# Will this change to a Trainium2 kernel pass its check?

The kernel runs 3 model parts in a row (vith, stable3, phimoe) on the 8 cores of one Trainium2 chip. It is written with Tile and Bass and kept as a source tree under src/, which a build step joins into one file. The check builds it, runs it in the instruction-level simulator with the race detector on, and compares the outputs with a reference. The source before the change passes.

## The change

~~~diff
--- a/src/common/consts.py
+++ b/src/common/consts.py
@@ -11,9 +11,6 @@
         nc.vector.memset(self.filler[:], 0.0)
         self.ones = pool.tile([P, P], BF16, name="ones")
         nc.gpsimd.memset(self.ones[:], 1.0)
-        self.row0 = pool.tile([P, P], BF16, name="row0")
-        nc.gpsimd.memset(self.row0[:], 0.0)
-        nc.gpsimd.memset(self.row0[0:1, :], 1.0)
         self.power = pool.tile([P, 1], F32, name="power")
         nc.gpsimd.memset(self.power[:], -0.5)
         self.mask_q = self._mask(cx, "mask_q", -1, 1)
--- a/src/common/exchange.py
+++ b/src/common/exchange.py
@@ -1,4 +1,4 @@
-from src.common.base import EVERYONE
+from src.common.base import EVERYONE, ROWS
 class Round:
     def __init__(self, cx, bufs, name):
         self.bufs = bufs
@@ -6,13 +6,17 @@
         self.block = cx.tc.collective(replica_groups=EVERYONE, shared_outs=outs, sems=len(outs), stream=name)
         self.cc = self.block.__enter__()
         self.sems = dict(zip(bufs, self.cc.sems))
-    def push(self, name, in_, out=None, **form):
-        inc = self.cc.remote_dma_broadcast_einops(self.bufs[name] if out is None else out, in_, remote_sem=self.sems[name], **form)
+    def _push(self, name, moves, form, pattern, sizes):
+        inc = 0
+        for out, in_ in moves:
+            inc += self.cc.remote_dma_broadcast_einops(out, in_, remote_sem=self.sems[name], sizes=sizes, **{form: pattern})
         self.cc.wait_inc(self.sems[name], inc, acquire=[self.bufs[name]])
-    def gather(self, name, in_, pattern, out=None, **sizes):
-        self.push(name, in_, out, repeat=pattern, sizes=sizes)
-    def deal(self, name, part, blocks, width):
-        self.push(name, part, rearrange="R (S j) (u c) -> S (u j) R c", sizes=dict(u=blocks, c=width))
+    def gather(self, name, moves, pattern, **sizes):
+        self._push(name, moves, "repeat", pattern, sizes)
+    def deal(self, name, part, rows, width):
+        buf = self.bufs[name]
+        moves = [(buf[b * rows : (b + 1) * rows], part[:, :, b * width : (b + 1) * width]) for b in range(buf.shape[0] // rows)]
+        self._push(name, moves, "rearrange", "R (S j) t c -> S (t j) R c", dict(c=width, t=rows // ROWS))
     def close(self):
         self.block.__exit__(None, None, None)
 
--- a/src/common/rows.py
+++ b/src/common/rows.py
@@ -1,28 +1,24 @@
-from src.common.base import ALU, BF16, F32, P, ROWS, spans
+from src.common.base import ALU, BF16, F32, P, spans
 class Blocks:
-    def __init__(self, cx, blocks, name):
+    def __init__(self, cx, blocks, rows, name):
         nc = cx.nc
-        self.n, tiles = blocks, P // (blocks * ROWS)
-        n = tiles * ROWS
-        e = cx.keep.tile([n, tiles, blocks, ROWS], BF16, name=f"{name}_e")
-        src = cx.c.ident[:n, :n].rearrange("p (t j) -> p t j", j=ROWS)
+        self.n, self.rows, self.all = blocks, rows, blocks * rows
+        e = cx.work.tile([rows, blocks, rows], BF16, name=f"{name}_e", tag="setup_e", bufs=1)
         for b in range(blocks):
-            nc.vector.tensor_copy(out=e[:, :, b, :], in_=src)
+            nc.vector.tensor_copy(out=e[:, b, :], in_=cx.c.ident[:rows, :rows])
         ps = cx.ps_m.tile([P, 512], F32, name="mm", tag="mm")
-        flat = e[:].rearrange("p t b j -> p (t b j)")
-        nc.tensor.matmul(ps[:, :P], flat, flat, start=True, stop=True)
-        self.avg = cx.keep.tile([P, P], F32, name=f"{name}_avg")
-        nc.vector.tensor_scalar(out=self.avg[:], in0=ps[:, :P], scalar1=1.0 / blocks, scalar2=None, op0=ALU.mult)
-        sel = cx.keep.tile([blocks, tiles, blocks, ROWS], BF16, name=f"{name}_sel")
-        one = cx.c.ident[:blocks, :blocks].unsqueeze(2).to_broadcast([blocks, blocks, ROWS])
-        for t in range(tiles):
-            nc.vector.tensor_copy(out=sel[:, t, :, :], in_=one)
-        self.sel = sel[:].rearrange("b t c j -> b (t c j)")
+        flat = e[:].rearrange("p b r -> p (b r)")
+        nc.tensor.matmul(ps[: self.all, : self.all], flat, flat, start=True, stop=True)
+        self.avg = cx.keep.tile([self.all, self.all], F32, name=f"{name}_avg")
+        nc.vector.tensor_scalar(out=self.avg[:], in0=ps[: self.all, : self.all], scalar1=1.0 / blocks, scalar2=None, op0=ALU.mult)
+        sel = cx.keep.tile([blocks, blocks, rows], BF16, name=f"{name}_sel")
+        nc.vector.tensor_copy(out=sel[:], in_=cx.c.ident[:blocks, :blocks].unsqueeze(2).to_broadcast([blocks, blocks, rows]))
+        self.sel = sel[:].rearrange("b c r -> b (c r)")
     def spread(self, cx, vec, out, width):
         for a, b in spans(width):
             ps = cx.ps_t.tile([P, 512], F32, name="tp", tag="tp")
-            cx.nc.tensor.matmul(ps[:, : b - a], self.sel, vec[:, a:b], start=True, stop=True)
-            cx.nc.scalar.copy(out=out[:, a:b], in_=ps[:, : b - a])
+            cx.nc.tensor.matmul(ps[: self.all, : b - a], self.sel, vec[:, a:b], start=True, stop=True)
+            cx.nc.scalar.copy(out=out[: self.all, a:b], in_=ps[: self.all, : b - a])
 def summed(cx, ps, got, rows, a, b, extra, moved=()):
     nc = cx.nc
     terms = [(m, x, c, d) for m, x, c, d in moved]
@@ -31,8 +27,8 @@
         terms.append((one[:rows, :rows], t, 0, b - a))
     for i, (m, x, c, d) in enumerate(terms):
         nc.tensor.matmul(ps[:rows, c:d], m, x, start=i == 0, stop=i == len(terms) - 1)
-def row_stats(cx, pieces, rows, blocks, eps, name):
-    nc, pool = cx.nc, cx.work
+def row_stats(cx, pieces, blocks, eps, name):
+    nc, pool, rows = cx.nc, cx.work, blocks.all
     st = pool.tile([P, 4, 6], F32, name=f"{name}_st", tag="ln_st")
     for i, x in enumerate(pieces):
         nc.vector.bn_stats(out=st[:rows, i, :], in_=x)
@@ -41,7 +37,7 @@
     nc.vector.scalar_tensor_tensor(out=mv[:rows, 1:2], in0=mv[:rows, 0:1], scalar=mv[:rows, 0:1], in1=mv[:rows, 1:2], op0=ALU.mult, op1=ALU.add)
     yield
     ps = cx.ps_t.tile([P, 512], F32, name="tp", tag="tp")
-    nc.tensor.matmul(ps[:rows, :2], blocks.avg[:rows, :rows], mv[:rows, :], start=True, stop=True)
+    nc.tensor.matmul(ps[:rows, :2], blocks.avg[:], mv[:rows, :], start=True, stop=True)
     all_ = pool.tile([P, 2], F32, name=f"{name}_all", tag="ln_all")
     nc.vector.tensor_scalar(out=all_[:rows, :], in0=ps[:rows, :2], scalar1=0.0, scalar2=None, op0=ALU.add)
     rs = pool.tile([P, 1], F32, name=f"{name}_rs", tag="ln_rs", bufs=3)
@@ -60,36 +56,30 @@
         at = c.stop
     nc.vector.scalar_tensor_tensor(out=h[:rows, :width], in0=t[:rows, :width], scalar=rs[:rows, 0:1], in1=bias[:rows, :width], op0=ALU.mult, op1=ALU.add)
     return h
-def turned(cx, h, rows, blocks, width, out):
-    nc = cx.nc
-    nb = width // P
-    tiles = rows // (blocks * ROWS)
+def turned(cx, h, blocks, width, out):
+    nc, nb, n = cx.nc, width // P, blocks.rows
     ps = cx.ps_t.tile([P, 8, P], BF16, name="tp", tag="tp")
     for i in range(nb):
-        nc.tensor.transpose(out=ps[:, i, :rows], in_=h[:rows, i * P : (i + 1) * P], identity=cx.c.ident[:rows, :rows])
-    for b in range(blocks):
-        src = ps[:, :nb, :rows].rearrange("p i (t b j) -> p b i t j", t=tiles, b=blocks)[:, b]
-        dst = out[:, b * nb : (b + 1) * nb, :].rearrange("p i (t j) -> p i t j", t=tiles)
-        (nc.vector.tensor_copy if b % 2 else nc.scalar.copy)(out=dst, in_=src)
+        nc.tensor.transpose(out=ps[:, i, : blocks.all], in_=h[: blocks.all, i * P : (i + 1) * P], identity=cx.c.ident[: blocks.all, : blocks.all])
+    for b in range(blocks.n):
+        (nc.vector.tensor_copy if b % 2 else nc.scalar.copy)(out=out[:, b * nb : (b + 1) * nb, :], in_=ps[:, :nb, b * n : (b + 1) * n])
 class Picks:
-    def __init__(self, cx, pairs, few, many, name):
-        nc = cx.nc
-        tiles = P // (many * ROWS)
-        n = tiles * ROWS
-        src = cx.c.ident[:n, :n].rearrange("p (t j) -> p t j", j=ROWS)
+    def __init__(self, cx, pairs, few, pitch, many, name):
+        nc, n = cx.nc, P // many
+        src = cx.c.ident[:n, :n]
         side = []
-        for blocks in (few, many):
-            e = cx.work.tile([n, blocks, tiles, blocks, ROWS], BF16, name=f"{name}_{blocks}", tag=f"{name}_{blocks}", bufs=1)
-            nc.gpsimd.memset(e[:], 0.0)
+        for blocks, step in ((few, pitch), (many, n)):
+            e = cx.work.tile([n, blocks, blocks, step], BF16, name=f"{name}_{blocks}", tag=f"setup_{blocks}", bufs=1)
+            nc.vector.memset(e[:], 0.0)
             for b in range(blocks):
-                nc.gpsimd.tensor_copy(out=e[:, b, :, b, :], in_=src)
+                nc.vector.tensor_copy(out=e[:, b, b, :n], in_=src)
             side.append(e)
-        self.rows = tiles * few * ROWS
+        self.rows = few * pitch
         self.m = cx.arena.tile(name)
         self.at = {p: i for i, p in enumerate(pairs)}
         for p, i in self.at.items():
             ps = cx.ps_t.tile([P, 512], F32, name="tp", tag="tp")
-            l, r = (side[x][:, p[x]].rearrange("p t b j -> p (t b j)") for x in range(2))
+            l, r = (side[x][:, p[x]].rearrange("p b r -> p (b r)") for x in range(2))
             nc.tensor.matmul(ps[: self.rows, :P], l, r, start=True, stop=True)
             nc.vector.tensor_copy(out=self.m[: self.rows, i, :], in_=ps[: self.rows, :P])
     def __getitem__(self, pair):
--- a/src/main.py
+++ b/src/main.py
@@ -1,6 +1,6 @@
 from src.common.base import ALL_AXES
 from src.schedule import Program
-ROWS_SPLIT = ("vith_w_o", "vith_w_down", "stable3_w_o")
+ROWS_SPLIT = ("vith_w_down", "stable3_w_o")
 COLS_SPLIT = ("vith_w_q", "vith_w_k", "vith_w_v", "vith_w_up", "stable3_w_q", "stable3_w_k", "stable3_w_v", "phimoe_gates")
 VECS_SPLIT = ("vith_b_q", "vith_b_k", "vith_b_v", "vith_b_up")
 EXPERTS_SPLIT = ("phimoe_w_gate", "phimoe_w_up", "phimoe_w_down")
--- a/src/memory.py
+++ b/src/memory.py
@@ -9,11 +9,12 @@
     "v_wqkv": ((P, 3, 10, 160), BF16, 0, 0),
     "v_bias": ((P, 3, 160), BF16, 0, 0),
     "s_bias": ((P, 3, 320), BF16, 2, 11),
+    "s_b32": ((P, 20, 32), BF16, 2, 3),
     "mixT0": ((P, 3, P), BF16, 0, 13),
     "mixT1": ((P, 3, P), BF16, 0, 13),
     "v_qkT": ((P, 4, 768), BF16, 0, 1),
     "v_v": ((P, 6, 2, 81), BF16, 0, 1),
-    "v_wo": ((P, 2, 1280), BF16, 0, 1),
+    "v_wo": ((P, 10, 1280), BF16, 0, 4),
     "v_up": ((P, 10, 640), BF16, 0, 7),
     "v_down": ((P, 5, 1280), BF16, 0, 7),
     "s_w": ((P, 3, 10, 320), BF16, 1, 11),
@@ -21,7 +22,8 @@
     "s_wo": ((P, 3, 2560), BF16, 5, 13),
     "s_qkT": ((P, 8, 512), BF16, 7, 13),
     "s_v": ((P, 4, 4, 81), BF16, 7, 13),
-    "s_pick": ((64, 8, P), BF16, 0, 15),
+    "s_pickA": ((64, 8, P), BF16, 0, 13),
+    "s_pickB": ((P, 8, P), BF16, 0, 15),
     "p_g_m": ((P, 512), BF16, 8, 13),
     "p_b_m": ((P, 512), BF16, 8, 13),
     "p_gspread": ((P, 3, 2, P), BF16, 8, 15),
@@ -36,13 +38,13 @@
 for g, n, own, rows, mlp, end, deal, over in (("A", 2, 64, 2, 4, 4, 4, 6), ("B", 4, 128, 4, 5, 7, 7, 9)):
     PLAN |= {
         f"v_own{g}": ((own, 640), BF16, 0, rows),
-        f"v_part{g}": ((P, n, 1280), BF16, 1, rows),
-        f"v_goto{g}": ((own, 8, 640), BF16, 0, rows),
+        f"v_mix{g}": ((P, n, 2, 80), BF16, 1, rows),
+        f"v_goto{g}": ((own // 2, 8, 160), BF16, 0, rows),
         f"v_x1{g}": ((own, 640), F32, rows, over),
         f"v_h{g}": ((P, 10, n * 16), BF16, rows, mlp),
         f"v_hT{g}": ((P, 8, 10, n * 16), BF16, 0, end),
         f"v_hid{g}": ((P, 5, n, P), BF16, mlp, end),
-        f"v_part2{g}": ((P, n, 1280), BF16, mlp, end + 1),
+        f"v_part{g}": ((P, n, 1280), BF16, mlp, end + 1),
         f"v_gotm{g}": ((own, 8, 640), BF16, 0 if g == "A" else 5, over),
         f"v_y{g}": ((own, 640), BF16, over, END),
     }
--- a/src/phimoe/rows.py
+++ b/src/phimoe/rows.py
@@ -2,7 +2,7 @@
 from src.common.base import F32, P
 from src.phimoe import config as C
 def norm(cx, y1, acc, t, avg):
-    for stats in rows.row_stats(cx, [acc], P, avg, C.EPS, "p_m"):
+    for stats in rows.row_stats(cx, [acc], avg, C.EPS, "p_m"):
         if not stats:
             yield
     yield rows.scaled(cx, [y1[:]], *stats, P, t["g_m"], t["b_m"], C.BLOCK, "p_m")
--- a/src/schedule.py
+++ b/src/schedule.py
@@ -19,7 +19,7 @@
         self.A = cx.arena = Arena(cx, PLAN, LIMIT)
         self.stream = Stream(cx)
         self.x1, self.y0 = {}, {}
-        self.y1, self.part, self.buf, self.round = {}, {}, {}, None
+        self.y1, self.buf, self.round = {}, {}, None
     def start(self):
         cx, A = self.cx, self.A
         xs = [A.tile(f"v_x{t}") for t in range(V.TILES)]
@@ -29,8 +29,10 @@
         cx.pid_rows = bass.ds(cx.nc.sync.partition_id() * ROWS, ROWS)
         self.own = {g: v_weights.own_rows(cx, g) for g in V.GROUPS}
         self.vh = Heads(cx, "v", V.HEADS, V.TILES, V.SCALE, False)
-        self.avg2, self.avg4 = Blocks(cx, 2, "avg2"), Blocks(cx, 4, "avg4")
-        self.picks = Picks(cx, list(dict.fromkeys((p[0], p[1]) for p in S.PIECES + S.TAILS)), 2, 4, "s_pick")
+        self.blocks = {g: Blocks(cx, V.BLOCKS, n, f"v_{g}") for g, n in V.ROWS_OF.items()}
+        self.blocks4 = Blocks(cx, S.BLOCKS, P // S.BLOCKS, "s")
+        pairs = list(dict.fromkeys((p[0], p[1]) for p in S.PIECES + S.TAILS))
+        self.picks = {g: Picks(cx, pairs, V.BLOCKS, n, S.BLOCKS, f"s_pick{g}") for g, n in V.ROWS_OF.items()}
         self.turn = Turned(cx)
         self.open("v_gotoA", "v_gotoB", "v_hTA", "v_hTB", "v_gotmA")
         warm(cx, 24)
@@ -42,32 +44,33 @@
         for n in names:
             self.buf[n] = self.cx.dram(f"{n}_all", [CORES, *OUT[n]], BF16) if n in OUT else self.A.tile(n)
         self.round = Round(self.cx, {n: self.buf[n][tuple(slice(None) for _ in self.buf[n].shape)] for n in names}, names[0])
-    def deal_vith(self, name, g):
-        self.round.deal(f"v_got{name}{g}", self.part[g][:].rearrange("p t c -> p (t c)"), 2 * len(V.GROUPS[g]), V.BLOCK)
     def vith_attention(self):
         cx = self.cx
-        self.part = {g: self.A.tile(f"v_part{g}") for g in V.GROUPS}
-        return v_attention.steps(cx, self.vh, self.turn, self.vt["wo"], self.part, lambda g: self.deal_vith("o", g))
+        mix = {g: self.A.tile(f"v_mix{g}") for g in V.GROUPS}
+        def deal(g):
+            self.round.deal(f"v_goto{g}", mix[g][:].rearrange("p t h e -> p t (h e)"), V.ROWS_OF[g], V.COLS)
+        return v_attention.steps(cx, self.vh, mix, deal)
     def vith_rows(self, g):
         cx = self.cx
-        for out in v_rows.attention_out(cx, g, self.buf[f"v_goto{g}"], self.own[g], self.vt, self.avg2):
+        for out in v_rows.attention_out(cx, g, self.buf[f"v_goto{g}"], self.own[g], self.vt, self.blocks[g]):
             yield
         self.x1[g], h = out
         mine = self.A.tile(f"v_h{g}")
-        turned(cx, h, V.ROWS_OF[g], V.BLOCKS, V.BLOCK, mine)
-        self.round.gather(f"v_hT{g}", mine[:], "R p k n -> S p R k n")
+        turned(cx, h, self.blocks[g], V.BLOCK, mine)
+        self.round.gather(f"v_hT{g}", [(self.buf[f"v_hT{g}"][:], mine[:])], "R p k n -> S p R k n")
         yield
     def vith_mlp(self, g):
-        self.part[g] = self.A.tile(f"v_part2{g}")
-        yield from v_mlp.steps(self.cx, g, self.buf[f"v_hT{g}"], self.vt, self.part[g])
-        self.deal_vith("m", g)
+        part = self.A.tile(f"v_part{g}")
+        yield from v_mlp.steps(self.cx, g, self.buf[f"v_hT{g}"], self.vt, part)
+        self.round.deal(f"v_gotm{g}", part[:], V.ROWS_OF[g], V.BLOCK)
     def hand_over(self, g):
         cx = self.cx
-        self.y0[g], pieces = v_rows.layer_out(cx, g, self.buf[f"v_gotm{g}"], self.x1[g], self.vt, self.avg2)
-        for x in s_rows.norm(cx, self.y0[g], pieces, 64, self.avg2):
+        self.y0[g], pieces = v_rows.layer_out(cx, g, self.buf[f"v_gotm{g}"], self.x1[g], self.vt, self.blocks[g])
+        for x in s_rows.norm(cx, self.y0[g], pieces, self.blocks[g]):
             yield
-        out = self.buf[f"s_x{g}"][:].rearrange("p t (b c) -> p (t b) c", b=2)
-        self.round.gather(f"s_x{g}", x[:64, :], "R (u j) c -> S (R j) u c", out, j=ROWS)
+        buf, n = self.buf[f"s_x{g}"], V.ROWS_OF[g]
+        moves = [(buf[:, :, b * V.BLOCK : (b + 1) * V.BLOCK], x[b * n : b * n + 32, :]) for b in range(V.BLOCKS)]
+        self.round.gather(f"s_x{g}", moves, "R (t j) c -> S (R j) t c", t=2)
         yield
     def stable3_qkv(self, g):
         return s_qkv.steps(self.cx, self.sh, g, self.buf[f"s_x{g}"], self.st, self.st["bias"])
@@ -75,41 +78,42 @@
         cx, A = self.cx, self.A
         part, tail = A.tile(f"s_part{g}"), A.tile(f"s_tail{g}")
         yield from s_attention.steps(cx, self.sh, self.turn, g, self.st["wo"], part, tail)
-        self.round.deal(f"s_got{g}", part[:].rearrange("p t c -> p (t c)"), 8, S.NB)
-        self.round.deal(f"s_gott{g}", tail[:].rearrange("p t c -> p (t c)"), 8, S.LB)
+        self.round.deal(f"s_got{g}", part[:], 32, S.NB)
+        self.round.deal(f"s_gott{g}", tail[:], 32, S.LB)
     def stable3_out(self, g):
-        self.y1[g] = s_rows.layer_out(self.cx, g, self.buf[f"s_got{g}"], self.buf[f"s_gott{g}"], self.y0[g], self.picks)
+        self.y1[g] = s_rows.layer_out(self.cx, g, self.buf[f"s_got{g}"], self.buf[f"s_gott{g}"], self.y0[g], self.picks[g])
         yield
     def experts_norm(self):
         cx = self.cx
         yield from self.stable3_out("A")
         y, _, acc = self.y1["A"]
-        for h in p_rows.norm(cx, y, acc, self.pt, self.avg4):
+        for h in p_rows.norm(cx, y, acc, self.pt, self.blocks4):
             yield
         mine = self.A.tile("p_h")
-        turned(cx, h, P, M.BLOCKS, M.BLOCK, mine)
-        self.round.gather("p_hT", mine[:], "R p k n -> S p R k n")
+        turned(cx, h, self.blocks4, M.BLOCK, mine)
+        self.round.gather("p_hT", [(self.buf["p_hT"][:], mine[:])], "R p k n -> S p R k n")
         yield
     def experts(self):
         cx, A = self.cx, self.A
         hid, part = A.tile("p_hid"), A.tile("p_part")
         yield from experts.hidden(cx, self.buf["p_hT"], self.pt, self.gates, hid)
         yield from experts.down(cx, hid, self.pt, part)
-        self.round.deal("p_got", part[:].rearrange("p t c -> p (t c)"), 8, M.BLOCK)
+        self.round.deal("p_got", part[:], 32, M.BLOCK)
         self.y2 = p_rows.layer_out(cx, self.buf["p_got"], self.y1["A"][0])
-    def send(self, rows, n, out, tiles, blocks, width, first, name):
-        cx = self.cx
-        all_ = self.buf[name]
-        self.round.gather(name, rows[:n, :], "R n c -> S R n c")
+    def send(self, rows, n, out, tiles, width, first, name):
+        cx, all_ = self.cx, self.buf[name]
+        self.round.gather(name, [(all_[:, :, :], rows[:])], "R n c -> S R n c")
         o = cx.outs[out].rearrange("(t r j) c -> t r j c", r=CORES, j=ROWS)
-        for i, t in enumerate(tiles):
-            for b in range(blocks):
-                at = (i * blocks + b) * ROWS
+        for b in range(all_.shape[1] // n):
+            for i, t in enumerate(tiles):
+                at = b * n + i * ROWS
                 cx.nc.sync.dma_start(out=o[t, :, :, first + b * width : first + (b + 1) * width], in_=all_[:, at : at + ROWS, :])
+    def send_vith(self, g):
+        self.send(self.y0[g], V.ROWS_OF[g], 0, V.GROUPS[g], V.BLOCK, 0, f"y0{g}")
     def send_stable3(self, g):
         y, z, _ = self.y1[g]
-        self.send(y, P, 1, S.GROUPS[g], 4, S.NB, 0, f"y1{g}")
-        self.send(z, P, 1, S.GROUPS[g], 4, S.LB, S.NEXT, f"z1{g}")
+        self.send(y, 32, 1, S.GROUPS[g], S.NB, 0, f"y1{g}")
+        self.send(z, 32, 1, S.GROUPS[g], S.LB, S.NEXT, f"z1{g}")
     def second_layer(self):
         self.sh = Heads(self.cx, "s", S.HEADS, S.TILES, S.SCALE, True)
     def third_layer(self):
@@ -117,7 +121,7 @@
         self.pt, loads = p_weights.loads(cx)
         self.stream.load(loads + p_weights.expert_loads(cx, self.pt, 0))
     def spread_third(self):
-        p_weights.spread_vectors(self.cx, self.pt, self.avg4)
+        p_weights.spread_vectors(self.cx, self.pt, self.blocks4)
         self.gates = p_weights.spread_gates(self.cx, self.pt["gates"])
     def run(self):
         cx = self.cx
@@ -129,7 +133,7 @@
         self.start()
         self.st, loads = s_weights.loads(cx)
         load(loads)
-        v_weights.spread_vectors(cx, self.vt, self.avg2)
+        v_weights.spread_vectors(cx, self.vt, self.blocks["B"])
         weave(self.vith_attention())
         bias = s_weights.bias_row(cx, self.st)
         weave(bias, {-1: [self.vith_rows("A")]})
@@ -147,9 +151,9 @@
         run(qkv)
         weave(self.stable3_attention("B"), {2: [self.experts_norm()]})
         load(p_weights.down_loads(cx, self.pt))
-        weave(self.experts(), {1: [lambda: self.send(self.y0["A"], 64, 0, V.GROUPS["A"], 2, V.BLOCK, 0, "y0A")],
-            2: [self.stable3_out("B")], 3: [lambda: self.send(self.y0["B"], 128, 0, V.GROUPS["B"], 2, V.BLOCK, 0, "y0B")],
+        weave(self.experts(), {1: [lambda: self.send_vith("A")],
+            2: [self.stable3_out("B")], 3: [lambda: self.send_vith("B")],
             4: [lambda: self.send_stable3("A")], 6: [lambda: self.send_stable3("B")]})
-        self.send(self.y2, P, 2, (0, 1), 4, M.BLOCK, 0, "y2")
+        self.send(self.y2, 32, 2, (0, 1), M.BLOCK, 0, "y2")
         self.round.close()
 
--- a/src/stable3/qkv.py
+++ b/src/stable3/qkv.py
@@ -30,7 +30,7 @@
                 at += b - a
                 for k in range(C.NK):
                     nc.tensor.matmul(out, xT[i][:, k, :], w[:, j, k, a:b], start=k == 0, stop=False)
-                nc.tensor.matmul(out, cx.c.row0[:], bias[:, j, a:b], start=False, stop=True)
+                nc.tensor.matmul(out, cx.c.ones[:], bias[:, j, a:b], start=False, stop=True)
         cos, sin = t["cos"][:, tiles[i], :], t["sin"][:, tiles[i], :]
         turned(cx, nat[i], ps[:, 0, :480].rearrange("p (h e) -> p h e", e=80), 0, 6, cos, sin)
         turned(cx, nat[i], ps[:, 1, :160].rearrange("p (h e) -> p h e", e=80), 6, 2, cos, sin)
--- a/src/stable3/rows.py
+++ b/src/stable3/rows.py
@@ -1,13 +1,14 @@
 from src.common import rows
 from src.common.base import ALU, BF16, F32, P
 from src.stable3 import config as C
-def norm(cx, y0, pieces, n, avg):
-    for stats in rows.row_stats(cx, [p[:n] for p in pieces], n, avg, C.EPS, "s_a"):
+def norm(cx, y0, pieces, blocks):
+    for stats in rows.row_stats(cx, pieces, blocks, C.EPS, "s_a"):
         if not stats:
             yield
     mean, rs = stats
+    n = blocks.all
     x = cx.work.tile([P, 640], BF16, name="s_x", bufs=1)
-    cx.nc.vector.tensor_scalar(out=x[:n, :], in0=y0[:n, :], scalar1=mean[:n, 0:1], scalar2=rs[:n, 0:1], op0=ALU.subtract, op1=ALU.mult)
+    cx.nc.vector.tensor_scalar(out=x[:n, :], in0=y0[:], scalar1=mean[:n, 0:1], scalar2=rs[:n, 0:1], op0=ALU.subtract, op1=ALU.mult)
     yield x
 def layer_out(cx, group, got, tail, y0, picks):
     nc = cx.nc
--- a/src/stable3/weights.py
+++ b/src/stable3/weights.py
@@ -19,14 +19,17 @@
     return [(wo, wo[:n, k, :], cx.ins["stable3_w_o"][k * P : k * P + n, :]) for k, n in enumerate(C.WIDTHS)]
 def bias_row(cx, t):
     nc = cx.nc
-    t["bias"] = cx.arena.tile("s_bias")
-    nc.gpsimd.memset(t["bias"][:], 0.0)
+    bias = t["bias"] = cx.arena.tile("s_bias")
+    terms = [(x, h, k) for h, x in enumerate(("w", "low")) for k in range(C.NK)]
+    vec = cx.arena.tile("s_b32")
+    nc.gpsimd.memset(vec[:], 0.0)
+    nc.gpsimd.tensor_copy(out=vec[:, :, 0:1], in_=t["b_a"][:].rearrange("p h (k o) -> p (h k) o", o=1))
     for i in range(3):
         ps = cx.ps_m.tile([P, 512], F32, name="mm", tag="mm")
-        for k in range(C.NK):
-            for h, x in enumerate(("w", "low")):
-                nc.tensor.matmul(ps[0:1, : C.COLS], t["b_a"][:, h, k : k + 1], t[x][:, i, k, :], start=k == 0 and h == 0, stop=k == C.NK - 1 and h == 1)
-        nc.scalar.copy(out=t["bias"][0:1, i, :], in_=ps[0:1, : C.COLS])
+        for n, (x, h, k) in enumerate(terms):
+            g = n % 4
+            nc.tensor.matmul(ps[32 * g : 32 * g + 32, : C.COLS], vec[:, h * C.NK + k, :], t[x][:, i, k, :], start=n < 4, stop=n >= len(terms) - 4)
+        nc.scalar.copy(out=bias[:, i, :], in_=ps[:, : C.COLS])
         yield i
 def fold(cx, t):
     nc, w, low, g = cx.nc, t["w"], t["low"], t["g_a"]
--- a/src/vith/attention.py
+++ b/src/vith/attention.py
@@ -1,23 +1,15 @@
 from src.common.attention import Unit
 from src.common.base import BF16, P
-from src.common.matmul import wide_rows
 from src.common.order import pipeline
 from src.vith import config as C
-def steps(cx, hs, turn, wo, parts, finished):
+def steps(cx, hs, mixes, finished):
     units, ends = [], {}
     for g, tiles in C.GROUPS.items():
         for i in range(0, len(tiles), 2):
-            mix = cx.work.tile([P, 2, C.HEADS, 80], BF16, name="v_mix", tag="mix", bufs=3)
-            units += [Unit(hs, tiles[i : i + 2], [h], mix) for h in range(C.HEADS)]
-            ends[len(units) - 1] = g, i, i + 2 == len(tiles)
-    def share(u):
-        if u not in ends:
-            return
-        g, i, last = ends[u]
-        lhs = [turn(units[u].mix, j, (128, 32)) for j in range(2)]
-        for j in range(2):
-            wide_rows(cx, lhs[j], lambda k, a, b: wo[:, k, a:b], C.WIDTH, lambda a, b: parts[g][:, i + j, a:b], j)
-        if last:
-            finished(g)
-    return pipeline(len(units), (0, lambda u: units[u].scores()), (1, lambda u: units[u].lift()), (2, lambda u: units[u].blend()), (3, share), (1, lambda u: units[u].weights()))
+            units += [Unit(hs, tiles[i : i + 2], [h], mixes[g][:, i : i + 2]) for h in range(C.HEADS)]
+        ends[len(units) - 1] = g
+    def end(u):
+        if u in ends:
+            finished(ends[u])
+    return pipeline(len(units), (0, lambda u: units[u].scores()), (1, lambda u: units[u].lift()), (2, lambda u: units[u].blend()), (2, end), (1, lambda u: units[u].weights()))
 
--- a/src/vith/config.py
+++ b/src/vith/config.py
@@ -9,5 +9,5 @@
 EPS = 1e-6
 SCALE = 0.111803399
 GROUPS = {"A": (2, 3), "B": (4, 5, 0, 1)}
-ROWS_OF = {"A": 64, "B": 128}
+ROWS_OF = {"A": 32, "B": 64}
 
--- a/src/vith/qkv.py
+++ b/src/vith/qkv.py
@@ -17,7 +17,7 @@
         out = ps[:, : 3 * C.COLS].rearrange("p (i n) -> p i n", i=3)
         for k in range(C.NK):
             nc.tensor.matmul(out, hT[t][:, k, :], w[:, :, k, :], start=k == 0, stop=False)
-        nc.tensor.matmul(out, cx.c.row0[:], bias[:], start=False, stop=True)
+        nc.tensor.matmul(out, cx.c.ones[:], bias[:], start=False, stop=True)
         nat[t] = cx.work.tile([P, 2 * C.HEADS, 80], BF16, name="v_nat")
         nc.scalar.copy(out=nat[t][:].rearrange("p h e -> p (h e)"), in_=ps[:, : 2 * C.COLS])
         nc.scalar.copy(out=hs.v[:, t, :, :80], in_=ps[:, 2 * C.COLS : 3 * C.COLS].rearrange("p (h e) -> p h e", h=C.HEADS))
--- a/src/vith/rows.py
+++ b/src/vith/rows.py
@@ -1,30 +1,44 @@
 from src.common import rows
-from src.common.base import F32, P, spans
+from src.common.base import BF16, F32, P, spans
 from src.vith import config as C
 HALF = 320
 def attention_out(cx, group, got, own, t, blocks):
     nc, n = cx.nc, C.ROWS_OF[group]
+    tp = cx.ps_t.tile([P, 16, 64], BF16, name="tp", tag="tp")
+    flat = got[:].rearrange("r s c -> r (s c)")
+    for k in range(C.NK):
+        nc.tensor.transpose(out=tp[:, k, :n], in_=flat[:, k * P : (k + 1) * P], identity=cx.c.ident[:n, :n])
+    mT = cx.work.tile([P, C.NK, 64], BF16, name="v_mT", bufs=1)
+    nc.vector.tensor_copy(out=mT[:, :5, :n], in_=tp[:, :5, :n])
+    nc.scalar.copy(out=mT[:, 5:, :n], in_=tp[:, 5 : C.NK, :n])
     x1 = cx.arena.tile(f"v_x1{group}")
     ps = cx.ps_s.tile([P, 2, 512], F32, name="sc", tag="sc")
     pieces = []
     for i, (a, b) in enumerate(spans(C.BLOCK, HALF)):
-        bias = [(blocks.sel[:, :n], t["b_o"][:, a:b], 0, b - a)]
-        rows.summed(cx, ps[:, i, :], got, n, a, b, [own], bias)
-        pieces.append(ps[:n, i, : b - a])
-        nc.scalar.copy(out=x1[:n, a:b], in_=pieces[-1])
-    for stats in rows.row_stats(cx, pieces, n, blocks, C.EPS, "v_m"):
+        out = ps[: blocks.all, i, : b - a]
+        terms = [(cx.c.ident[: blocks.all], [own[:, a:b]] * C.BLOCKS), (blocks.sel, [t["b_o"][:, a:b]] * C.BLOCKS)]
+        terms += [(mT[:, k, :n], [t["wo"][:, k, x * C.BLOCK + a : x * C.BLOCK + b] for x in range(C.BLOCKS)]) for k in range(C.NK)]
+        for k, (lhs, rhs) in enumerate(terms):
+            for x in range(C.BLOCKS):
+                part = slice(x * n, (x + 1) * n)
+                nc.tensor.matmul(out[part], lhs[:, part] if k < 2 else lhs, rhs[x], start=k == 0, stop=k == len(terms) - 1)
+        pieces.append(out)
+        nc.scalar.copy(out=x1[:, a:b], in_=out)
+        if i == 0:
+            yield
+    for stats in rows.row_stats(cx, pieces, blocks, C.EPS, "v_m"):
         if not stats:
             yield
-    yield x1, rows.scaled(cx, [x1[:n, :]], *stats, n, t["g_m"], t["b_m"], C.BLOCK, "v_m")
+    yield x1, rows.scaled(cx, [x1[:]], *stats, blocks.all, t["g_m"], t["b_m"], C.BLOCK, "v_m")
 def layer_out(cx, group, got, x1, t, blocks):
-    nc, n = cx.nc, C.ROWS_OF[group]
+    nc, n = cx.nc, blocks.all
     y = cx.arena.tile(f"v_y{group}")
     ps = cx.ps_s.tile([P, 2, 512], F32, name="sc", tag="sc")
     pieces = []
     for i, (a, b) in enumerate(spans(C.BLOCK, HALF)):
-        bias = [(blocks.sel[:, :n], t["b_down"][:, a:b], 0, b - a)]
+        bias = [(blocks.sel, t["b_down"][:, a:b], 0, b - a)]
         rows.summed(cx, ps[:, i, :], got, n, a, b, [x1], bias)
         pieces.append(ps[:n, i, : b - a])
-        nc.scalar.copy(out=y[:n, a:b], in_=pieces[-1])
+        nc.scalar.copy(out=y[:, a:b], in_=pieces[-1])
     return y, pieces
 
--- a/src/vith/weights.py
+++ b/src/vith/weights.py
@@ -33,12 +33,8 @@
     ins, t = cx.ins, {}
     for n in ("wo", "up", "down"):
         t[n] = cx.arena.tile(f"v_{n}")
-    nc = cx.nc
-    nc.gpsimd.memset(t["wo"][32:64, 1, :], 0.0)
-    nc.gpsimd.memset(t["wo"][64:, 1, :], 0.0)
     t["b_up"] = cx.keep.tile([P, C.NM], BF16, name="v_b_up")
-    w_o = ins["vith_w_o"]
-    loads = [(t["wo"], t["wo"][:, 0, :], w_o[0:P, :]), (t["wo"], t["wo"][: C.COLS - P, 1, :], w_o[P:, :])]
+    loads = [(t["wo"], t["wo"][:], ins["vith_w_o"].rearrange("(k p) n -> p k n", p=P))]
     for n in ("b_o", "g_m", "b_m", "b_down"):
         t[n] = cx.keep.tile([C.BLOCKS, C.BLOCK], BF16, name=f"v_{n}_row")
         loads.append((t[n], t[n][:], ins[f"vith_{n}"].rearrange("(b c) -> b c", b=C.BLOCKS)))
@@ -51,12 +47,12 @@
         row, t[n] = t[n], cx.arena.tile(f"v_{n}")
         blocks.spread(cx, row, t[n], C.BLOCK)
 def own_rows(cx, group):
-    tiles = C.GROUPS[group]
+    tiles, n = C.GROUPS[group], C.ROWS_OF[group]
     x = cx.arena.tile(f"v_own{group}")
     src = cx.ins["vith_x"].rearrange("(t p) (b c) -> t b p c", p=P, b=C.BLOCKS)
-    for i, t in enumerate(tiles):
-        for b in range(C.BLOCKS):
-            at = (i * C.BLOCKS + b) * ROWS
+    for b in range(C.BLOCKS):
+        for i, t in enumerate(tiles):
+            at = b * n + i * ROWS
             cx.nc.sync.dma_start(out=x[at : at + ROWS, :], in_=src[t, b, cx.pid_rows, :])
     return x
 
~~~

## Review

The change touches the exchange, row layouts, memory plan, attention output and bias matmuls. What does start() in src/schedule.py open and run, and which deal and gather calls follow it?

~~~text
$ cat -n src/schedule.py | sed -n '1,80p'
1	import concourse.bass as bass
2	from src.common.arena import Arena
3	from src.common.attention import Heads, Turned
4	from src.common.base import BF16, CORES, P, ROWS
5	from src.common.context import Context
6	from src.common.exchange import Round
7	from src.common.matmul import warm
8	from src.common.order import chain, run, some, weave
9	from src.common.rows import Blocks, Picks, turned
10	from src.common.stream import Stream
11	from src.memory import LIMIT, PLAN
12	from src.phimoe import config as M, experts, rows as p_rows, weights as p_weights
13	from src.stable3 import attention as s_attention, config as S, qkv as s_qkv, rows as s_rows, weights as s_weights
14	from src.vith import attention as v_attention, config as V, mlp as v_mlp, qkv as v_qkv, rows as v_rows, weights as v_weights
15	OUT = {"y0A": (64, V.BLOCK), "y0B": (P, V.BLOCK), "y1A": (P, S.NB), "z1A": (P, S.LB), "y1B": (P, S.NB), "z1B": (P, S.LB), "y2": (P, M.BLOCK)}
16	class Program:
17	    def __init__(self, tc, ins, outs):
18	        cx = self.cx = Context(tc, ins, outs)
19	        self.A = cx.arena = Arena(cx, PLAN, LIMIT)
20	        self.stream = Stream(cx)
21	        self.x1, self.y0 = {}, {}
22	        self.y1, self.part, self.buf, self.round = {}, {}, {}, None
23	    def start(self):
24	        cx, A = self.cx, self.A
25	        xs = [A.tile(f"v_x{t}") for t in range(V.TILES)]
26	        first, loads = v_weights.first_loads(cx, xs)
27	        self.vt, rest = v_weights.rest_loads(cx)
28	        self.stream.load(loads + rest)
29	        cx.pid_rows = bass.ds(cx.nc.sync.partition_id() * ROWS, ROWS)
30	        self.own = {g: v_weights.own_rows(cx, g) for g in V.GROUPS}
31	        self.vh = Heads(cx, "v", V.HEADS, V.TILES, V.SCALE, False)
32	        self.avg2, self.avg4 = Blocks(cx, 2, "avg2"), Blocks(cx, 4, "avg4")
33	        self.picks = Picks(cx, list(dict.fromkeys((p[0], p[1]) for p in S.PIECES + S.TAILS)), 2, 4, "s_pick")
34	        self.turn = Turned(cx)
35	        self.open("v_gotoA", "v_gotoB", "v_hTA", "v_hTB", "v_gotmA")
36	        warm(cx, 24)
37	        w, bias = v_weights.fold_qkv(cx, first)
38	        run(v_qkv.steps(cx, self.vh, w, bias, xs))
39	    def open(self, *names):
40	        if self.round:
41	            self.round.close()
42	        for n in names:
43	            self.buf[n] = self.cx.dram(f"{n}_all", [CORES, *OUT[n]], BF16) if n in OUT else self.A.tile(n)
44	        self.round = Round(self.cx, {n: self.buf[n][tuple(slice(None) for _ in self.buf[n].shape)] for n in names}, names[0])
45	    def deal_vith(self, name, g):
46	        self.round.deal(f"v_got{name}{g}", self.part[g][:].rearrange("p t c -> p (t c)"), 2 * len(V.GROUPS[g]), V.BLOCK)
47	    def vith_attention(self):
48	        cx = self.cx
49	        self.part = {g: self.A.tile(f"v_part{g}") for g in V.GROUPS}
50	        return v_attention.steps(cx, self.vh, self.turn, self.vt["wo"], self.part, lambda g: self.deal_vith("o", g))
51	    def vith_rows(self, g):
52	        cx = self.cx
53	        for out in v_rows.attention_out(cx, g, self.buf[f"v_goto{g}"], self.own[g], self.vt, self.avg2):
54	            yield
55	        self.x1[g], h = out
56	        mine = self.A.tile(f"v_h{g}")
57	        turned(cx, h, V.ROWS_OF[g], V.BLOCKS, V.BLOCK, mine)
58	        self.round.gather(f"v_hT{g}", mine[:], "R p k n -> S p R k n")
59	        yield
60	    def vith_mlp(self, g):
61	        self.part[g] = self.A.tile(f"v_part2{g}")
62	        yield from v_mlp.steps(self.cx, g, self.buf[f"v_hT{g}"], self.vt, self.part[g])
63	        self.deal_vith("m", g)
64	    def hand_over(self, g):
65	        cx = self.cx
66	        self.y0[g], pieces = v_rows.layer_out(cx, g, self.buf[f"v_gotm{g}"], self.x1[g], self.vt, self.avg2)
67	        for x in s_rows.norm(cx, self.y0[g], pieces, 64, self.avg2):
68	            yield
69	        out = self.buf[f"s_x{g}"][:].rearrange("p t (b c) -> p (t b) c", b=2)
70	        self.round.gather(f"s_x{g}", x[:64, :], "R (u j) c -> S (R j) u c", out, j=ROWS)
71	        yield
72	    def stable3_qkv(self, g):
73	        return s_qkv.steps(self.cx, self.sh, g, self.buf[f"s_x{g}"], self.st, self.st["bias"])
74	    def stable3_attention(self, g):
75	        cx, A = self.cx, self.A
76	        part, tail = A.tile(f"s_part{g}"), A.tile(f"s_tail{g}")
77	        yield from s_attention.steps(cx, self.sh, self.turn, g, self.st["wo"], part, tail)
78	        self.round.deal(f"s_got{g}", part[:].rearrange("p t c -> p (t c)"), 8, S.NB)
79	        self.round.deal(f"s_gott{g}", tail[:].rearrange("p t c -> p (t c)"), 8, S.LB)
80	    def stable3_out(self, g):
~~~

Those lines showed start(), whose five-buffer round is opened before the fold, and several deal and gather calls; the run order lies below line 80. In which order are the steps woven, and where are rounds closed and reopened?

~~~text
$ cat -n src/schedule.py | sed -n '80,154p'
80	    def stable3_out(self, g):
81	        self.y1[g] = s_rows.layer_out(self.cx, g, self.buf[f"s_got{g}"], self.buf[f"s_gott{g}"], self.y0[g], self.picks)
82	        yield
83	    def experts_norm(self):
84	        cx = self.cx
85	        yield from self.stable3_out("A")
86	        y, _, acc = self.y1["A"]
87	        for h in p_rows.norm(cx, y, acc, self.pt, self.avg4):
88	            yield
89	        mine = self.A.tile("p_h")
90	        turned(cx, h, P, M.BLOCKS, M.BLOCK, mine)
91	        self.round.gather("p_hT", mine[:], "R p k n -> S p R k n")
92	        yield
93	    def experts(self):
94	        cx, A = self.cx, self.A
95	        hid, part = A.tile("p_hid"), A.tile("p_part")
96	        yield from experts.hidden(cx, self.buf["p_hT"], self.pt, self.gates, hid)
97	        yield from experts.down(cx, hid, self.pt, part)
98	        self.round.deal("p_got", part[:].rearrange("p t c -> p (t c)"), 8, M.BLOCK)
99	        self.y2 = p_rows.layer_out(cx, self.buf["p_got"], self.y1["A"][0])
100	    def send(self, rows, n, out, tiles, blocks, width, first, name):
101	        cx = self.cx
102	        all_ = self.buf[name]
103	        self.round.gather(name, rows[:n, :], "R n c -> S R n c")
104	        o = cx.outs[out].rearrange("(t r j) c -> t r j c", r=CORES, j=ROWS)
105	        for i, t in enumerate(tiles):
106	            for b in range(blocks):
107	                at = (i * blocks + b) * ROWS
108	                cx.nc.sync.dma_start(out=o[t, :, :, first + b * width : first + (b + 1) * width], in_=all_[:, at : at + ROWS, :])
109	    def send_stable3(self, g):
110	        y, z, _ = self.y1[g]
111	        self.send(y, P, 1, S.GROUPS[g], 4, S.NB, 0, f"y1{g}")
112	        self.send(z, P, 1, S.GROUPS[g], 4, S.LB, S.NEXT, f"z1{g}")
113	    def second_layer(self):
114	        self.sh = Heads(self.cx, "s", S.HEADS, S.TILES, S.SCALE, True)
115	    def third_layer(self):
116	        cx = self.cx
117	        self.pt, loads = p_weights.loads(cx)
118	        self.stream.load(loads + p_weights.expert_loads(cx, self.pt, 0))
119	    def spread_third(self):
120	        p_weights.spread_vectors(self.cx, self.pt, self.avg4)
121	        self.gates = p_weights.spread_gates(self.cx, self.pt["gates"])
122	    def run(self):
123	        cx = self.cx
124	        with cx.tc.manual_schedule():
125	            self.order()
126	        cx.close()
127	    def order(self):
128	        cx, load = self.cx, self.stream.load
129	        self.start()
130	        self.st, loads = s_weights.loads(cx)
131	        load(loads)
132	        v_weights.spread_vectors(cx, self.vt, self.avg2)
133	        weave(self.vith_attention())
134	        bias = s_weights.bias_row(cx, self.st)
135	        weave(bias, {-1: [self.vith_rows("A")]})
136	        fold = s_weights.fold(cx, self.st)
137	        weave(self.vith_mlp("A"), {0: [fold], 2: [self.vith_rows("B")]})
138	        self.open("s_xA", "v_gotmB", "s_xB")
139	        load(s_weights.out_loads(cx, self.st))
140	        weave(self.vith_mlp("B"), {2: [self.hand_over("A")], 6: [self.second_layer]})
141	        self.third_layer()
142	        weave(self.stable3_qkv("A"), {2: [self.hand_over("B")], 3: [self.spread_third]})
143	        self.open("s_gotA", "s_gottA", "p_hT", "s_gotB", "s_gottB", "p_got", *OUT)
144	        qkv = self.stable3_qkv("B")
145	        weave(self.stable3_attention("A"), {0: [some(qkv, 2)]})
146	        load(p_weights.expert_loads(cx, self.pt, 1))
147	        run(qkv)
148	        weave(self.stable3_attention("B"), {2: [self.experts_norm()]})
149	        load(p_weights.down_loads(cx, self.pt))
150	        weave(self.experts(), {1: [lambda: self.send(self.y0["A"], 64, 0, V.GROUPS["A"], 2, V.BLOCK, 0, "y0A")],
151	            2: [self.stable3_out("B")], 3: [lambda: self.send(self.y0["B"], 128, 0, V.GROUPS["B"], 2, V.BLOCK, 0, "y0B")],
152	            4: [lambda: self.send_stable3("A")], 6: [lambda: self.send_stable3("B")]})
153	        self.send(self.y2, P, 2, (0, 1), 4, M.BLOCK, 0, "y2")
154	        self.round.close()
~~~

The order was shown: round one closes after vith_mlp A and vith_rows B, and v_weights.spread_vectors runs once, with blocks B in the change (64 rows a block, A has 32). New hazard: A reading g_m and b_m laid out for B. Which vectors does src/vith/weights.py spread, and how are wo and b_o loaded?

~~~text
$ cat -n src/vith/weights.py | sed -n '1,61p'
1	from src.common.base import ALU, BF16, F32, P, ROWS
2	from src.vith import config as C
3	def first_loads(cx, xs):
4	    ins, t = cx.ins, {}
5	    t["g_a"] = cx.keep.tile([P, C.NK], BF16, name="v_g_a")
6	    t["b_a"] = cx.keep.tile([P, C.NK], BF16, name="v_b_a")
7	    t["row"] = cx.keep.tile([1, 3, C.COLS], BF16, name="v_bqkv")
8	    t["raw"] = cx.arena.tile("v_raw")
9	    rows = [(x, x[:], ins["vith_x"][i * P : (i + 1) * P, :]) for i, x in enumerate(xs)]
10	    vec = [(t[n], t[n][:], ins[f"vith_{n}"].rearrange("(p k) -> p k", k=C.NK)) for n in ("g_a", "b_a")]
11	    bias = [(t["row"], t["row"][:, i, :], ins[f"vith_b_{n}"].rearrange("(o n) -> o n", o=1)) for i, n in enumerate("qkv")]
12	    w = [(t["raw"], t["raw"][:, i, :, :], ins[f"vith_w_{n}"].rearrange("(p k) n -> p k n", k=C.NK)) for i, n in enumerate("qkv")]
13	    return t, rows[:1] + w + vec + bias + rows[1:]
14	def fold_qkv(cx, t):
15	    nc, raw = cx.nc, t["raw"]
16	    ps = cx.ps_m.tile([P, 512], F32, name="mm", tag="mm")
17	    out = ps[0:1, : 3 * C.COLS].rearrange("p (i n) -> p i n", i=3)
18	    w = cx.arena.tile("v_wqkv")
19	    gain = cx.keep.tile([P, C.NK], F32, name="v_gain")
20	    nc.vector.tensor_copy(out=gain[:], in_=t["g_a"][:])
21	    for k in range(C.NK):
22	        nc.tensor.matmul(out, t["b_a"][:, k : k + 1], raw[:, :, k, :], start=k == 0, stop=False)
23	        if k % 2:
24	            nc.scalar.mul(w[:, :, k, :], raw[:, :, k, :], gain[:, k : k + 1])
25	        else:
26	            nc.vector.tensor_scalar(out=w[:, :, k, :], in0=raw[:, :, k, :], scalar1=gain[:, k : k + 1], scalar2=None, op0=ALU.mult)
27	    nc.tensor.matmul(out, cx.c.ones[0:1, 0:1], t["row"][:], start=False, stop=True)
28	    bias = cx.arena.tile("v_bias")
29	    nc.gpsimd.memset(bias[:], 0.0)
30	    nc.scalar.copy(out=bias[0:1], in_=out)
31	    return w, bias
32	def rest_loads(cx):
33	    ins, t = cx.ins, {}
34	    for n in ("wo", "up", "down"):
35	        t[n] = cx.arena.tile(f"v_{n}")
36	    nc = cx.nc
37	    nc.gpsimd.memset(t["wo"][32:64, 1, :], 0.0)
38	    nc.gpsimd.memset(t["wo"][64:, 1, :], 0.0)
39	    t["b_up"] = cx.keep.tile([P, C.NM], BF16, name="v_b_up")
40	    w_o = ins["vith_w_o"]
41	    loads = [(t["wo"], t["wo"][:, 0, :], w_o[0:P, :]), (t["wo"], t["wo"][: C.COLS - P, 1, :], w_o[P:, :])]
42	    for n in ("b_o", "g_m", "b_m", "b_down"):
43	        t[n] = cx.keep.tile([C.BLOCKS, C.BLOCK], BF16, name=f"v_{n}_row")
44	        loads.append((t[n], t[n][:], ins[f"vith_{n}"].rearrange("(b c) -> b c", b=C.BLOCKS)))
45	    loads += [(t["b_up"], t["b_up"][:], ins["vith_b_up"].rearrange("(m p) -> p m", p=P))]
46	    loads += [(t["up"], t["up"][:], ins["vith_w_up"].rearrange("(k p) n -> p k n", p=P))]
47	    loads += [(t["down"], t["down"][:], ins["vith_w_down"].rearrange("(m p) n -> p m n", p=P))]
48	    return t, loads
49	def spread_vectors(cx, t, blocks):
50	    for n in ("g_m", "b_m"):
51	        row, t[n] = t[n], cx.arena.tile(f"v_{n}")
52	        blocks.spread(cx, row, t[n], C.BLOCK)
53	def own_rows(cx, group):
54	    tiles = C.GROUPS[group]
55	    x = cx.arena.tile(f"v_own{group}")
56	    src = cx.ins["vith_x"].rearrange("(t p) (b c) -> t b p c", p=P, b=C.BLOCKS)
57	    for i, t in enumerate(tiles):
58	        for b in range(C.BLOCKS):
59	            at = (i * C.BLOCKS + b) * ROWS
60	            cx.nc.sync.dma_start(out=x[at : at + ROWS, :], in_=src[t, b, cx.pid_rows, :])
61	    return x
~~~

src/vith/weights.py spreads g_m and b_m once, through one Blocks object; b_o and b_down stay as two-row tiles, and wo loads by k. For A the change makes rows 32 to 63 the second block, but B's sel gives rows 0 to 63 the first. Does scaled() in src/common/rows.py take gain and bias from the leading rows?

~~~text
$ cat -n src/common/rows.py | sed -n '1,80p'
1	from src.common.base import ALU, BF16, F32, P, ROWS, spans
2	class Blocks:
3	    def __init__(self, cx, blocks, name):
4	        nc = cx.nc
5	        self.n, tiles = blocks, P // (blocks * ROWS)
6	        n = tiles * ROWS
7	        e = cx.keep.tile([n, tiles, blocks, ROWS], BF16, name=f"{name}_e")
8	        src = cx.c.ident[:n, :n].rearrange("p (t j) -> p t j", j=ROWS)
9	        for b in range(blocks):
10	            nc.vector.tensor_copy(out=e[:, :, b, :], in_=src)
11	        ps = cx.ps_m.tile([P, 512], F32, name="mm", tag="mm")
12	        flat = e[:].rearrange("p t b j -> p (t b j)")
13	        nc.tensor.matmul(ps[:, :P], flat, flat, start=True, stop=True)
14	        self.avg = cx.keep.tile([P, P], F32, name=f"{name}_avg")
15	        nc.vector.tensor_scalar(out=self.avg[:], in0=ps[:, :P], scalar1=1.0 / blocks, scalar2=None, op0=ALU.mult)
16	        sel = cx.keep.tile([blocks, tiles, blocks, ROWS], BF16, name=f"{name}_sel")
17	        one = cx.c.ident[:blocks, :blocks].unsqueeze(2).to_broadcast([blocks, blocks, ROWS])
18	        for t in range(tiles):
19	            nc.vector.tensor_copy(out=sel[:, t, :, :], in_=one)
20	        self.sel = sel[:].rearrange("b t c j -> b (t c j)")
21	    def spread(self, cx, vec, out, width):
22	        for a, b in spans(width):
23	            ps = cx.ps_t.tile([P, 512], F32, name="tp", tag="tp")
24	            cx.nc.tensor.matmul(ps[:, : b - a], self.sel, vec[:, a:b], start=True, stop=True)
25	            cx.nc.scalar.copy(out=out[:, a:b], in_=ps[:, : b - a])
26	def summed(cx, ps, got, rows, a, b, extra, moved=()):
27	    nc = cx.nc
28	    terms = [(m, x, c, d) for m, x, c, d in moved]
29	    for t in [t[:rows, a:b] for t in extra] + [got[:rows, r, a:b] for r in range(8)]:
30	        one = cx.c.ident_f if t.dtype == F32 else cx.c.ident
31	        terms.append((one[:rows, :rows], t, 0, b - a))
32	    for i, (m, x, c, d) in enumerate(terms):
33	        nc.tensor.matmul(ps[:rows, c:d], m, x, start=i == 0, stop=i == len(terms) - 1)
34	def row_stats(cx, pieces, rows, blocks, eps, name):
35	    nc, pool = cx.nc, cx.work
36	    st = pool.tile([P, 4, 6], F32, name=f"{name}_st", tag="ln_st")
37	    for i, x in enumerate(pieces):
38	        nc.vector.bn_stats(out=st[:rows, i, :], in_=x)
39	    mv = pool.tile([P, 2], F32, name=f"{name}_mv", tag="ln_mv", bufs=3)
40	    nc.vector.bn_aggr(out=mv[:rows, :], in_=st[:rows, : len(pieces), :])
41	    nc.vector.scalar_tensor_tensor(out=mv[:rows, 1:2], in0=mv[:rows, 0:1], scalar=mv[:rows, 0:1], in1=mv[:rows, 1:2], op0=ALU.mult, op1=ALU.add)
42	    yield
43	    ps = cx.ps_t.tile([P, 512], F32, name="tp", tag="tp")
44	    nc.tensor.matmul(ps[:rows, :2], blocks.avg[:rows, :rows], mv[:rows, :], start=True, stop=True)
45	    all_ = pool.tile([P, 2], F32, name=f"{name}_all", tag="ln_all")
46	    nc.vector.tensor_scalar(out=all_[:rows, :], in0=ps[:rows, :2], scalar1=0.0, scalar2=None, op0=ALU.add)
47	    rs = pool.tile([P, 1], F32, name=f"{name}_rs", tag="ln_rs", bufs=3)
48	    nc.vector.scalar_tensor_tensor(out=rs[:rows, :], in0=all_[:rows, 0:1], scalar=all_[:rows, 0:1], in1=all_[:rows, 1:2], op0=ALU.mult, op1=ALU.subtract, reverse1=True)
49	    nc.vector.tensor_scalar(out=rs[:rows, :], in0=rs[:rows, :], scalar1=eps, scalar2=None, op0=ALU.add)
50	    nc.gpsimd.tensor_tensor(out=rs[:rows, :], in0=rs[:rows, :], in1=cx.c.power[:rows, :], op=ALU.pow)
51	    yield all_, rs
52	def scaled(cx, pieces, mean, rs, rows, gain, bias, width, name):
53	    nc = cx.nc
54	    h = cx.work.tile([P, 640], BF16, name=f"{name}_h", tag="rows_h", bufs=1)
55	    t = cx.work.tile([P, 640], F32, name=f"{name}_t", tag="rows_t", bufs=1)
56	    at = 0
57	    for x in pieces:
58	        c = slice(at, at + x.shape[-1])
59	        nc.vector.scalar_tensor_tensor(out=t[:rows, c], in0=x, scalar=mean[:rows, 0:1], in1=gain[:rows, c], op0=ALU.subtract, op1=ALU.mult)
60	        at = c.stop
61	    nc.vector.scalar_tensor_tensor(out=h[:rows, :width], in0=t[:rows, :width], scalar=rs[:rows, 0:1], in1=bias[:rows, :width], op0=ALU.mult, op1=ALU.add)
62	    return h
63	def turned(cx, h, rows, blocks, width, out):
64	    nc = cx.nc
65	    nb = width // P
66	    tiles = rows // (blocks * ROWS)
67	    ps = cx.ps_t.tile([P, 8, P], BF16, name="tp", tag="tp")
68	    for i in range(nb):
69	        nc.tensor.transpose(out=ps[:, i, :rows], in_=h[:rows, i * P : (i + 1) * P], identity=cx.c.ident[:rows, :rows])
70	    for b in range(blocks):
71	        src = ps[:, :nb, :rows].rearrange("p i (t b j) -> p b i t j", t=tiles, b=blocks)[:, b]
72	        dst = out[:, b * nb : (b + 1) * nb, :].rearrange("p i (t j) -> p i t j", t=tiles)
73	        (nc.vector.tensor_copy if b % 2 else nc.scalar.copy)(out=dst, in_=src)
74	class Picks:
75	    def __init__(self, cx, pairs, few, many, name):
76	        nc = cx.nc
77	        tiles = P // (many * ROWS)
78	        n = tiles * ROWS
79	        src = cx.c.ident[:n, :n].rearrange("p (t j) -> p t j", j=ROWS)
80	        side = []
~~~

scaled() (src/common/rows.py 59 and 61) reads gain[:rows] and bias[:rows], with 64 rows for A. Where does reference.py set the values of g_m and b_m?

~~~text
$ grep -rnE 'g_m|b_m|random|normal|uniform' reference.py
11:    return (shift + scale * jax.random.normal(key, shape, jnp.float32)).astype(jnp.bfloat16)
18:    logits = jax.random.normal(key, (tokens, experts), jnp.float32)
23:    ks = jax.random.split(jax.random.key(0), 33)
24:    return {'vith_x': _draw(ks[0], (768, 1280), 1.0, 0.0), 'vith_g_a': _draw(ks[1], (1280,), 0.1, 1.0), 'vith_b_a': _draw(ks[2], (1280,), 0.1, 0.0), 'vith_w_q': _draw(ks[3], (1280, 1280), 0.036336, 0.0), 'vith_b_q': _draw(ks[4], (1280,), 0.1, 0.0), 'vith_w_k': _draw(ks[5], (1280, 1280), 0.036336, 0.0), 'vith_b_k': _
35:def _vith(x, g_a, b_a, w_q, b_q, w_k, b_k, w_v, b_v, w_o, b_o, g_m, b_m, w_up, b_up, w_down, b_down):
36:    x, g_a, b_a, w_q, b_q, w_k, b_k, w_v, b_v, w_o, b_o, g_m, b_m, w_up, b_up, w_down, b_down = (a.astype(jnp.float32) for a in (x, g_a, b_a, w_q, b_q, w_k, b_k, w_v, b_v, w_o, b_o, g_m, b_m, w_up, b_up, w_down, b_down))
45:    h = _ln(x, g_m, b_m, 1e-06)
68:def _phimoe(x, g_m, b_m, w_gate, w_up, w_down, gates):
69:    x, g_m, b_m, w_gate, w_up, w_down, gates = (a.astype(jnp.float32) for a in (x, g_m, b_m, w_gate, w_up, w_down, gates))
70:    h = _ln(x, g_m, b_m, 1e-06)
76:def reference(vith_x, vith_g_a, vith_b_a, vith_w_q, vith_b_q, vith_w_k, vith_b_k, vith_w_v, vith_b_v, vith_w_o, vith_b_o, vith_g_m, vith_b_m, vith_w_up, vith_b_up, vith_w_down, vith_b_down, stable3_g_a, stable3_b_a, stable3_w_q, stable3_w_k, stable3_w_v, stable3_w_o, stable3_cos, stable3_sin, phimoe_g_m, phimoe_b_m,
77:    y0 = _vith(vith_x, vith_g_a, vith_b_a, vith_w_q, vith_b_q, vith_w_k, vith_b_k, vith_w_v, vith_b_v, vith_w_o, vith_b_o, vith_g_m, vith_b_m, vith_w_up, vith_b_up, vith_w_down, vith_b_down)
79:    y2 = _phimoe(y1[:256, :2048], phimoe_g_m, phimoe_b_m, phimoe_w_gate, phimoe_w_up, phimoe_w_down, phimoe_gates)
~~~

reference.py line 24 draws vith_g_a with scale 0.1 around 1.0, and the line is cut before g_m. What are the scales of vith_g_m, vith_b_m, vith_w_up and vith_w_down, and how does _vith use h after line 45?

~~~text
$ cat -n reference.py | sed -n '8,55p'
8	kernel_name = 'stack_vith_stable3_phimoe'
9	
10	def _draw(key, shape, scale, shift):
11	    return (shift + scale * jax.random.normal(key, shape, jnp.float32)).astype(jnp.bfloat16)
12	
13	def _angles(first, count, width, base):
14	    steps = base ** (-jnp.arange(0, width, 2, dtype=jnp.float32) / width)
15	    return jnp.arange(first, first + count, dtype=jnp.float32)[:, None] * steps[None, :]
16	
17	def _gates(key, tokens, experts, picks):
18	    logits = jax.random.normal(key, (tokens, experts), jnp.float32)
19	    cut = jnp.sort(logits, axis=-1)[:, experts - picks][:, None]
20	    return jax.nn.softmax(jnp.where(logits >= cut, logits, -jnp.inf), axis=-1)
21	
22	def setup_inputs():
23	    ks = jax.random.split(jax.random.key(0), 33)
24	    return {'vith_x': _draw(ks[0], (768, 1280), 1.0, 0.0), 'vith_g_a': _draw(ks[1], (1280,), 0.1, 1.0), 'vith_b_a': _draw(ks[2], (1280,), 0.1, 0.0), 'vith_w_q': _draw(ks[3], (1280, 1280), 0.036336, 0.0), 'vith_b_q': _draw(ks[4], (1280,), 0.1, 0.0), 'vith_w_k': _draw(ks[5], (1280, 1280), 0.036336, 0.0), 'vith_b_k': _draw(ks[6], (1280,), 0.1, 0.0), 'vith_w_v': _draw(ks[7], (1280, 1280), 0.027951, 0.0), 'vith_b_v': _draw(ks[8], (1280,), 0.1, 0.0), 'vith_w_o': _draw(ks[9], (1280, 1280), 0.055902, 0.0), 'vith_b_o': _draw(ks[10], (1280,), 0.1, 0.0), 'vith_g_m': _draw(ks[11], (1280,), 0.1, 1.0), 'vith_b_m': _draw(ks[12], (1280,), 0.1, 0.0), 'vith_w_up': _draw(ks[13], (1280, 5120), 0.027951, 0.0), 'vith_b_up': _draw(ks[14], (5120,), 0.1, 0.0), 'vith_w_down': _draw(ks[15], (5120, 1280), 0.013975, 0.0), 'vith_b_down': _draw(ks[16], (1280,), 0.1, 0.0), 'stable3_g_a': _draw(ks[19], (2560,), 0.1, 
25	
26	def _ln(v, gain, bias, eps):
27	    c = v - jnp.mean(v, axis=-1, keepdims=True)
28	    return c * jax.lax.rsqrt(jnp.mean(c * c, axis=-1, keepdims=True) + eps) * gain + bias
29	
30	def _turn_stable3(v, cos, sin):
31	    n = cos.shape[-1]
32	    lo, hi, rest = (v[..., :n].copy(), v[..., n:2 * n].copy(), v[..., 2 * n:].copy())
33	    return jnp.concatenate([lo * cos - hi * sin, hi * cos + lo * sin, rest], axis=-1)
34	
35	def _vith(x, g_a, b_a, w_q, b_q, w_k, b_k, w_v, b_v, w_o, b_o, g_m, b_m, w_up, b_up, w_down, b_down):
36	    x, g_a, b_a, w_q, b_q, w_k, b_k, w_v, b_v, w_o, b_o, g_m, b_m, w_up, b_up, w_down, b_down = (a.astype(jnp.float32) for a in (x, g_a, b_a, w_q, b_q, w_k, b_k, w_v, b_v, w_o, b_o, g_m, b_m, w_up, b_up, w_down, b_down))
37	    h = _ln(x, g_a, b_a, 1e-06)
38	    q = (h @ w_q + b_q).reshape(768, 16, 1, 80)
39	    k = (h @ w_k + b_k).reshape(768, 16, 80)
40	    val = (h @ w_v + b_v).reshape(768, 16, 80)
41	    s = jnp.einsum('tkge,rke->kgtr', q, k) * 0.111803399
42	    mix = jnp.einsum('kgtr,rke->tkge', jax.nn.softmax(s, axis=-1), val).reshape(768, 1280)
43	    y = mix @ w_o + b_o
44	    x = x + y
45	    h = _ln(x, g_m, b_m, 1e-06)
46	    pre = h @ w_up + b_up
47	    hid = jax.nn.gelu(pre, approximate=True)
48	    y = hid @ w_down + b_down
49	    x = x + y
50	    return x.astype(jnp.bfloat16)
51	
52	def _stable3(x, g_a, b_a, w_q, w_k, w_v, w_o, cos, sin):
53	    x, g_a, b_a, w_q, w_k, w_v, w_o, cos, sin = (a.astype(jnp.float32) for a in (x, g_a, b_a, w_q, w_k, w_v, w_o, cos, sin))
54	    h = _ln(x, g_a, b_a, 1e-06)
55	    q = (h @ w_q).reshape(512, 32, 1, 80)
~~~

reference.py line 24 gives g_m scale 0.1 around 1.0, b_m 0.1 around 0.0, w_up 0.027951 and w_down 0.013975, so the halves of the gains differ and h feeds the MLP. PSUM room comes next: the change uses a [P, 16, 64] tile in ps_t. What pools and buffer counts does src/common/context.py set?

~~~text
$ cat -n src/common/context.py | sed -n '1,20p'
1	from contextlib import ExitStack
2	from src.common.consts import Consts
3	class Context:
4	    def __init__(self, tc, ins, outs):
5	        self.tc, self.nc, self.ins, self.outs = tc, tc.nc, ins, outs
6	        self.stack = ExitStack()
7	        self.keep = self.pool("keep", 1)
8	        self.work = self.pool("work", 2)
9	        self.ps_t = self.psum("ps_t", 2)
10	        self.ps_m = self.psum("ps_m", 2)
11	        self.ps_s = self.psum("ps_s", 2)
12	        self.c = Consts(self)
13	    def pool(self, name, bufs):
14	        return self.stack.enter_context(self.tc.sbuf_pool(name=name, bufs=bufs))
15	    def psum(self, name, bufs):
16	        return self.stack.enter_context(self.tc.psum_pool(name=name, bufs=bufs))
17	    def dram(self, name, shape, dtype):
18	        return self.nc.dram_tensor(name, shape, dtype)
19	    def close(self):
20	        self.stack.close()
~~~

src/common/context.py gives two buffers for each PSUM pool; a [P, 16, 64] BF16 tile takes 16*64*2 = 2048 bytes a partition. New hazard: attention_out yields at i == 0 while its sc tile is still needed. vith_rows B is woven with vith_mlp A: does src/vith/mlp.py allocate sc tiles between two yields?

~~~text
$ cat -n src/vith/mlp.py | sed -n '1,19p'
1	from src.common.base import ACT, CORES, F32, P
2	from src.common.matmul import pair_rows
3	from src.vith import config as C
4	def steps(cx, group, hT, t, part):
5	    nc = cx.nc
6	    nt = len(C.GROUPS[group])
7	    hid = cx.arena.tile(f"v_hid{group}")
8	    for m in range(C.NM):
9	        ps = cx.ps_m.tile([P, 512], F32, name="mm", tag="mm")
10	        out = ps[:, : nt * P].rearrange("p (s n) -> p s n", s=CORES)
11	        for k in range(C.NK):
12	            nc.tensor.matmul(out, t["up"][:, k, m * P : (m + 1) * P], hT[:, :, k, :], start=k == 0, stop=k == C.NK - 1)
13	        src = ps[:, : nt * P].rearrange("p (s t j) -> p t s j", s=CORES, t=nt)
14	        dst = hid[:, m, :, :].rearrange("p t (s j) -> p t s j", s=CORES)
15	        nc.scalar.activation(dst, src, ACT.Gelu_apprx_tanh, bias=t["b_up"][:, m : m + 1])
16	        yield m
17	    for i in range(nt):
18	        pair_rows(cx, [hid[:, m, i, :] for m in range(C.NM)], lambda m, a, b: t["down"][:, m, a:b], C.WIDTH, lambda a, b: part[:, i, a:b], i)
19	        yield C.NM + i
~~~

mlp.py uses mm tiles in steps 0 to NM-1. How do weave, chain and pipeline in src/common/order.py interleave the steps, and so how many main steps fall between the new yield and the row statistics?

~~~text
$ cat -n src/common/order.py | sed -n '1,32p'
1	def pipeline(n, *stages):
2	    for step in range(n + max(lag for lag, _ in stages)):
3	        for lag, f in stages:
4	            if 0 <= step - lag < n:
5	                f(step - lag)
6	        yield step
7	def weave(main, fillers=()):
8	    live, fillers = [], dict(fillers)
9	    def fill(step):
10	        for f in fillers.get(step, ()):
11	            if hasattr(f, "__next__"):
12	                live.append(f)
13	            else:
14	                f()
15	        for g in [g for g in live if next(g, live) is live]:
16	            live.remove(g)
17	    fill(-1)
18	    for step, _ in enumerate(main):
19	        fill(step)
20	    run(*live)
21	def run(*gens):
22	    for g in gens:
23	        for _ in g:
24	            pass
25	def chain(*gens):
26	    for g in gens:
27	        yield from g
28	def some(gen, n):
29	    for _ in range(n):
30	        if next(gen, gen) is gen:
31	            return
32	        yield
~~~

weave runs a filler once a step, so B's sc tile, begun at step 2, is last read at step 3. Which PSUM pool and tag does the helper in src/common/matmul.py allocate for the row products of mlp.py's last nt steps?

~~~text
$ cat -n src/common/matmul.py | sed -n '1,20p'
1	from src.common.base import F32, P, spans
2	def wide_rows(cx, lhs, rhs, width, put, turn):
3	    nc = cx.nc
4	    for i, (a, b) in enumerate(spans(width)):
5	        ps = cx.ps_m.tile([P, 512], F32, name="mm", tag="mm")
6	        for k, x in enumerate(lhs):
7	            nc.tensor.matmul(ps[:, : b - a], x, rhs(k, a, b), start=k == 0, stop=k == len(lhs) - 1)
8	        (nc.scalar.copy if (i + turn) % 2 == 0 else nc.vector.tensor_copy)(out=put(a, b), in_=ps[:, : b - a])
9	def pair_rows(cx, lhs, rhs, width, put, turn):
10	    nc = cx.nc
11	    for i, (a, b) in enumerate(spans(width, 1024)):
12	        ps = cx.ps_s.tile([P, 2 * 512], F32, name="sc", tag="sc")
13	        for c, d in spans(b - a):
14	            for k, x in enumerate(lhs):
15	                nc.tensor.matmul(ps[:, c:d], x, rhs(k, a + c, a + d), start=k == 0, stop=k == len(lhs) - 1)
16	        (nc.scalar.copy if (i + turn) % 2 == 0 else nc.vector.tensor_copy)(out=put(a, b), in_=ps[:, : b - a])
17	def warm(cx, n, columns=512):
18	    ps = cx.ps_t.tile([P, 512], F32, name="tp", tag="tp")
19	    for _ in range(n):
20	        cx.nc.tensor.matmul(ps[:, :columns], cx.c.ident[:], cx.c.filler[:, :columns], start=True, stop=True)
~~~

mlp.py uses sc tiles only in its last nt steps: no sc tile falls between. Over the whole of src, which lines name spread_vectors, g_m or b_m, so that a second spread for A could be found?

~~~text
$ grep -rnE 'spread_vectors|g_m|b_m|\.spread\(' src
src/schedule.py:120:        p_weights.spread_vectors(self.cx, self.pt, self.avg4)
src/schedule.py:132:        v_weights.spread_vectors(cx, self.vt, self.avg2)
src/vith/rows.py:18:    yield x1, rows.scaled(cx, [x1[:n, :]], *stats, n, t["g_m"], t["b_m"], C.BLOCK, "v_m")
src/vith/weights.py:42:    for n in ("b_o", "g_m", "b_m", "b_down"):
src/vith/weights.py:49:def spread_vectors(cx, t, blocks):
src/vith/weights.py:50:    for n in ("g_m", "b_m"):
src/vith/weights.py:52:        blocks.spread(cx, row, t[n], C.BLOCK)
src/phimoe/rows.py:8:    yield rows.scaled(cx, [y1[:]], *stats, P, t["g_m"], t["b_m"], C.BLOCK, "p_m")
src/phimoe/weights.py:7:    for n in ("g_m", "b_m"):
src/phimoe/weights.py:25:def spread_vectors(cx, t, blocks):
src/phimoe/weights.py:26:    for n in ("g_m", "b_m"):
src/phimoe/weights.py:28:        blocks.spread(cx, row, t[n], C.BLOCK)
src/memory.py:5:PLAN |= {f"v_{n}": ((P, 640), BF16, 0, 4) for n in ("g_m", "b_m")}
src/memory.py:25:    "p_g_m": ((P, 512), BF16, 8, 13),
src/memory.py:26:    "p_b_m": ((P, 512), BF16, 8, 13),
~~~

The grep over src/ answered: line 132 of src/schedule.py is the only call that spreads the vith g_m and b_m, and the change passes it blocks["B"].

## Verdict

1. The change reorders rows from (tile, block, 16) to (block, tile, 16): block 1 starts at row 32 in A, at row 64 in B. Before, A's 64 rows had the layout of the first 64 rows of a 128-row spread, so one spread (src/schedule.py 132) served both groups.
2. Now that sole spread uses blocks["B"], whose sel maps rows 0 to 63 to block 0. scaled() (src/common/rows.py 59 and 61) reads gain[:rows] and bias[:rows] with 64 rows for A. Rows 32 to 63 of A, holding columns 640 to 1279, get g_m and b_m of columns 0 to 639. reference.py 24 draws both with scale 0.1, so they differ; the wrong h feeds the MLP of tiles 2 and 3. This fires.
3. PSUM slots: B's sc tile spans the new yield, but weave puts mm work of src/vith/mlp.py there (steps 0 to NM-1), beside the fold woven in from step 0 (src/schedule.py 136 and 137), whose body is not printed; the pair_rows sc tiles come later. No cycle of waits is seen among the sc tiles of these two files.
4. Bias with ones: v_bias is zeroed outside row 0 (src/vith/weights.py 29, 30). The s_bias copy fills all four groups of 32 rows, and ones sums the partial rows.
5. Open: total SBUF, encoding of split sends, and tolerance, none printed. Step 2 weighs most: wrong values.

Forecast: wrong values.

## The check

~~~text
tile_stack_vith_stable3_phimoe.py: 29 modules, 1065 lines
Relative error of output 0 in the simulator: 4.260e-02
Relative error of output 1 in the simulator: 7.402e-02
Relative error of output 2 in the simulator: 9.730e-02
E   AssertionError: relative error 4.260016e-02 > 2e-2 in output 0
E   assert 0.04260016300210125 < 0.02
1 failed
~~~

## Finding the cause

The run answered: it stopped at the comparison, error 4.260016e-02 against 2e-2 in output 0, and no earlier failure was printed. The patch gives A and B their own spread gains and biases. Does output 0 then stay under 2e-2, and do outputs 1 and 2 follow?

The message names a relative error of 4.260016e-02 against 2e-2 in output 0, with 7.402e-02 and 9.730e-02 in outputs 1 and 2. The change puts whole blocks one after the other: block 1 starts at row 32 in A and at row 64 in B. The changed line v_weights.spread_vectors(cx, self.vt, self.blocks["B"]) in src/schedule.py still lays out one copy of g_m and b_m, by B's sel. attention_out hands this copy to scaled() for both groups, and scaled() reads gain[:rows] and bias[:rows]. For A, rows is 64, and those 64 rows all carry block 0, so A's rows 32 to 63 are scaled with the wrong half of both vectors. The wrong h enters the MLP of tiles 2 and 3, and the later layers take its output.

~~~diff
--- a/src/memory.py
+++ b/src/memory.py
@@ -2,7 +2,7 @@
 LIMIT = 154 * 1024
 END = 16
 PLAN = {f"v_x{t}": ((P, 1280), BF16, 0, 0) for t in range(6)}
-PLAN |= {f"v_{n}": ((P, 640), BF16, 0, 4) for n in ("g_m", "b_m")}
+PLAN |= {f"v_{n}{g}": ((own, 640), BF16, 0, rows) for g, own, rows in (("A", 64, 2), ("B", P, 4)) for n in ("g_m", "b_m")}
 PLAN |= {f"p_{n}{x}": ((P, 16, 448), BF16, 12 if x else 8, END) for n in ("gate", "up") for x in range(2)}
 PLAN |= {
     "v_raw": ((P, 3, 10, 160), BF16, 0, 0),
--- a/src/schedule.py
+++ b/src/schedule.py
@@ -133,7 +133,7 @@
         self.start()
         self.st, loads = s_weights.loads(cx)
         load(loads)
-        v_weights.spread_vectors(cx, self.vt, self.blocks["B"])
+        v_weights.spread_vectors(cx, self.vt, self.blocks)
         weave(self.vith_attention())
         bias = s_weights.bias_row(cx, self.st)
         weave(bias, {-1: [self.vith_rows("A")]})
--- a/src/vith/rows.py
+++ b/src/vith/rows.py
@@ -29,7 +29,7 @@
     for stats in rows.row_stats(cx, pieces, blocks, C.EPS, "v_m"):
         if not stats:
             yield
-    yield x1, rows.scaled(cx, [x1[:]], *stats, blocks.all, t["g_m"], t["b_m"], C.BLOCK, "v_m")
+    yield x1, rows.scaled(cx, [x1[:]], *stats, blocks.all, t[f"g_m{group}"], t[f"b_m{group}"], C.BLOCK, "v_m")
 def layer_out(cx, group, got, x1, t, blocks):
     nc, n = cx.nc, blocks.all
     y = cx.arena.tile(f"v_y{group}")
--- a/src/vith/weights.py
+++ b/src/vith/weights.py
@@ -44,8 +44,9 @@
     return t, loads
 def spread_vectors(cx, t, blocks):
     for n in ("g_m", "b_m"):
-        row, t[n] = t[n], cx.arena.tile(f"v_{n}")
-        blocks.spread(cx, row, t[n], C.BLOCK)
+        for g in C.GROUPS:
+            t[n + g] = cx.arena.tile(f"v_{n}{g}")
+            blocks[g].spread(cx, t[n], t[n + g], C.BLOCK)
 def own_rows(cx, group):
     tiles, n = C.GROUPS[group], C.ROWS_OF[group]
     x = cx.arena.tile(f"v_own{group}")
~~~

The kernel likely passes, with all three relative errors under 2e-2. The plan gains two 64-row tiles of 640*2 = 1280 bytes a partition each, in phases 0 to 2; the arena likely still finds a placement under its limit.

~~~text
tile_stack_vith_stable3_phimoe.py: 29 modules, 1066 lines
Relative error of output 0 in the simulator: 3.379e-03
Relative error of output 1 in the simulator: 5.009e-03
Relative error of output 2 in the simulator: 6.045e-03
1 passed
~~~

The fix was run again with one part left out at a time (lines of the changed kernel):
- src/memory.py:5: needed; without it: E   KeyError: 'v_g_mA'
- src/schedule.py:136: needed; without it: E   TypeError: 'common_rows__Blocks' object is not subscriptable
- src/vith/rows.py:32: needed; without it: E   IndexError: slice (None, Some(64), None) for dimension 0 is out of range [0, 2] for [2, 640]
- src/vith/weights.py:47: needed; without it: E   KeyError: 'v_g_m'

## Why

The change puts block 1 at row 32 in group A and at row 64 in group B, but src/schedule.py still spread g_m and b_m once for both groups, with blocks["B"]. In src/common/rows.py, scaled() reads gain[:rows] and bias[:rows], so A's rows 32 to 63 took block 0's values instead of block 1's. The run failed with a relative error of 4.260016e-02 against 2e-2 in output 0. With a spread and tiles for each group it passed, at 3.379e-03 in output 0, which bears the cause out; the runs do not separate the share of g_m from that of b_m.

One shared spread held while A's row layout equalled the first 64 rows of B's, failed once the two layouts differed, and a spread for each group then held.

Read before the verdict: src/schedule.py:1-80, src/schedule.py:80-154, src/vith/weights.py:1-61, src/common/rows.py:1-80, reference.py:8-55, src/common/context.py:1-20, src/vith/mlp.py:1-19, src/common/order.py:1-32, src/common/matmul.py:1-20.
